# Will this change to a Trainium2 kernel pass its check?

The kernel runs 3 model parts in a row (internlm, longf, tinymoe) on the 8 cores of one Trainium2 chip. It is written with Tile and Bass and kept as a source tree under src/, which a build step joins into one file. The check builds it, runs it in the instruction-level simulator with the race detector on, and compares the outputs with a reference. The source before the change passes.

## The change

~~~diff
--- a/src/internlm/loads.py
+++ b/src/internlm/loads.py
@@ -17,11 +17,11 @@
     yield x[0]
     yield from projection_loads(k, plan, 0, (1, 2))
     yield x[1]
+    yield from projection_loads(k, plan, 1, (1, 2))
     yield from angle_loads(k, plan, 0)
-    yield from projection_loads(k, plan, 1, (1, 2))
+    yield x[2]
     yield from projection_loads(k, plan, 0, (0,))
     yield from projection_loads(k, plan, 1, (0,))
-    yield x[2]
     yield from angle_loads(k, plan, 1)
     yield from x[3:]
 def output_loads(k, plan, core):
--- a/src/internlm/plan.py
+++ b/src/internlm/plan.py
@@ -7,12 +7,11 @@
         a = k.arena
         tiles = range(TILES)
         self.x = [a.sbuf("x", [P, WIDTH], BF16, C + 4096 * i, "load-attn1") for i in tiles]
-        size, at, self.w = STEPS // CHUNKS, C + 20_480, []
-        for c in range(CHUNKS):
-            self.w.append([])
-            for name, width in WEIGHTS:
-                self.w[c].append(a.sbuf(name, [P, size, width], BF16, at, "load-attn1"))
-                at += size * width * 2
+        s, self.w = k.area(C + 20_480, C + 36_864), [[None] * len(WEIGHTS) for _ in range(CHUNKS)]
+        for w in (1, 2, 0):
+            for c in range(CHUNKS):
+                name, width = WEIGHTS[w]
+                self.w[c][w] = s.take(name, [P, STEPS // CHUNKS, width], BF16, "load-attn1" if w else "load-attn2")
         self.xT = Ring(a, "xT", [P, STEPS, P], BF16, A, 2, "attn1")
         s = k.area(GATHERED, D + 36_864)
         self.near_parts = {i: s.take("near_parts", [P, READ], BF16, "load-attn2") for i in tiles if i}
@@ -22,7 +21,7 @@
         self.y_near = {i: s.take("y_near", [P, READ], BF16, "load-attn2") for i in tiles if i}
         self.y_rows = {i: s.take("y_rows", [ROWS, READ], BF16, "attn1-ffn2") for i in tiles if i}
         self.x_rows = s.take("x_rows", [OWN, WIDTH], BF16, "load-crit2")
-        self.first_xT = a.sbuf("first_xT", [P, STEPS, P], BF16, s.at, "attn1")
+        self.first_xT = a.sbuf("first_xT", [P, STEPS, P], BF16, s.at, "attn1-attn2")
         self.y_far = s.take("y_far", [OWN, FAR], BF16, "crit2-moe")
         self.y_first = s.take("y_first", [ROWS, READ], BF16, "crit2-moe")
         self.far = k.nc.dram_tensor("far", [CORES, OWN, FAR], BF16)
--- a/src/score.py
+++ b/src/score.py
@@ -20,6 +20,8 @@
 flip_query = step("flip_query")
 weigh = step("weigh")
 flip_weights = step("flip_weights")
+begin_weights = step("begin_weights")
+end_weights = step("end_weights")
 mix = step("mix")
 near_part = step("near_part")
 near_sum = step("near_sum")
@@ -67,23 +69,24 @@
 load_lower = step("load_lower")
 INTERNLM = (
     spread_gain(), wake(20), scale(0), flip(0), stats(0), load_w_o(), load_biases(), load_rows(), load_lift(1),
-    kv(0, 0), scale(1), flip(1), stats(1), scale(2), kv(0, 1), turn_key(), load_heads(), late_consts(),
-    kv(1, 0), flip(2), kv(1, 1), flip_key(), q(1, 0), stats(2), q(1, 1), scale(3), turn(1), stats(3),
-    kv(2, 0), flip(3), kv(2, 1), flip_heads(1), q(2, 0), weigh(1), q(2, 1), scale(4), turn(2),
-    kv(3, 0), flip_weights(1), kv(3, 1), flip_heads(2), mix(1), q(3, 0), weigh(2), near_part(1), q(3, 1), turn(3), stats(4),
-    flip(4), flip_weights(2), kv(4, 0), flip_heads(3), mix(2), weigh(3), kv(4, 1), near_part(2), near_sum(1), q(4, 0), q(4, 1),
-    flip_weights(3), turn(4), mix(3), q(0, 0), near_part(3), q(0, 1), mark(1), load_lift(0, after=1), load_lower(0),
+    kv(0, 0), scale(1), flip(1), stats(1), kv(0, 1), turn_key(), scale(2), load_heads(),
+    kv(1, 0), kv(1, 1), flip_key(), flip(2), stats(2), q(1, 0), q(1, 1), scale(3), turn(1),
+    kv(2, 0), flip(3), stats(3), kv(2, 1), flip_heads(1), q(2, 0), weigh(1), q(2, 1), scale(4), turn(2), late_consts(),
+    kv(3, 0), flip_weights(1), kv(3, 1), flip_heads(2), mix(1), q(3, 0), weigh(2), q(3, 1), turn(3), near_part(1), stats(4),
+    flip(4), flip_weights(2), kv(4, 0), flip_heads(3), mix(2), weigh(3), kv(4, 1), near_part(2), q(4, 0), q(4, 1),
+    flip_weights(3), turn(4), mix(3), flip_heads(4), near_part(3),
 )
 CROSSING = (
-    turn_query(), near_sum(2), near_consts(), flip_heads(4), flip_query(), weigh(4), flip2(0), project2(0), near_sum(3), flip_heads2(0),
-    flip_weights(4), weigh(0), flip2(1), mix(4), project2(1), near_part(4), flip_heads2(1), flip2(2), project2(2), flip_heads2(2),
+    near_sum(1), near_sum(2), near_sum(3), mark_sent(1), load_lift(0, 0, after=1), near_consts(), flip2(0), project2(0), flip2(1),
+    flip_heads2(0), project2(1), flip_heads2(1), begin_weights(4), flip2(2), project2(2), end_weights(4), flip_heads2(2),
 )
 LONGF = (
-    near_attend(0), near(0), near_attend(1), flip_weights(0), far_part(1), near_attend(2), near_attend(3), mix(0),
-    flip_rows(), weigh2(0), near_sum(4),
-    near(1), far_part(2), near(2), near(3), near(4), near(5), near(6),
-    far_part(3), weigh2(1), flip2(3), project2(3), load_small(),
-    near(7), mark_sent(3), load_lift(2, after=3), flip_heads2(3), far_part(4), far_part(0), load_own(), widen_gain(),
+    near_attend(0), near(0), near_attend(1), flip_weights(4), near_attend(2), mix(4), near_attend(3), mark_sent(2),
+    load_lift(0, 1, after=2), load_lower(0),
+    near_part(4), q(0, 0), q(0, 1), turn_query(), flip_rows(), flip_query(), far_part(1),
+    near(1), near(2), far_part(2), near_sum(4), near(3), near(4), near(5), near(6),
+    weigh(0), far_part(3), flip_weights(0), mix(0), flip2(3), project2(3), load_small(),
+    near(7), mark_sent(3), load_lift(2, after=3), flip_heads2(3), far_part(4), far_part(0), weigh2(0), weigh2(1), load_own(), widen_gain(),
 )
 TINYMOE = (
     flip3(), far_sum(), links(), flip_weights2(0), mix2(0), weigh2(2), flip_weights2(1), lift(0, 0), mix2(1), lift(0, 1),
~~~

## Review

The diff adds begin_weights and end_weights to src/score.py, moves flip_weights(4) and late_consts, and gives load_lift a second argument, yet it defines no step body. Where are these steps, flip_weights, mark_sent and load_lift defined, and do the bodies for the two new names already exist in src/?

~~~text
$ grep -rnE 'begin_weights|end_weights|flip_weights\b|mark_sent|load_lift|def step|late_consts|first_xT|load-attn2' src
src/tinymoe/pipeline.py:10:    def step(self, k, plan, x, before, sums):
src/score.py:6:def step(name):
src/score.py:22:flip_weights = step("flip_weights")
src/score.py:31:late_consts = step("late_consts")
src/score.py:48:mark_sent = step("mark_sent")
src/score.py:66:load_lift = step("load_lift")
src/score.py:69:    spread_gain(), wake(20), scale(0), flip(0), stats(0), load_w_o(), load_biases(), load_rows(), load_lift(1),
src/score.py:70:    kv(0, 0), scale(1), flip(1), stats(1), scale(2), kv(0, 1), turn_key(), load_heads(), late_consts(),
src/score.py:73:    kv(3, 0), flip_weights(1), kv(3, 1), flip_heads(2), mix(1), q(3, 0), weigh(2), near_part(1), q(3, 1), turn(3), stats(4),
src/score.py:74:    flip(4), flip_weights(2), kv(4, 0), flip_heads(3), mix(2), weigh(3), kv(4, 1), near_part(2), near_sum(1), q(4, 0), q(4, 1),
src/score.py:75:    flip_weights(3), turn(4), mix(3), q(0, 0), near_part(3), q(0, 1), mark(1), load_lift(0, after=1), load_lower(0),
src/score.py:79:    flip_weights(4), weigh(0), flip2(1), mix(4), project2(1), near_part(4), flip_heads2(1), flip2(2), project2(2), flip_heads2(2),
src/score.py:82:    near_attend(0), near(0), near_attend(1), flip_weights(0), far_part(1), near_attend(2), near_attend(3), mix(0),
src/score.py:86:    near(7), mark_sent(3), load_lift(2, after=3), flip_heads2(3), far_part(4), far_part(0), load_own(), widen_gain(),
src/score.py:91:    weigh2(3), mix2(2), lift(0, 2), lift(0, 3), flip_weights2(3), mix2(3), own(0), load_lower(1), load_lift(3),
src/score.py:93:    spread_norm(0), spread_norm(1), lower(0), lift(2, 0), lift(2, 1), own(1), lift(2, 2), lift(2, 3), own(2), mark_sent(6),
src/score.py:94:    load_lift(4, after=6), load_lower(3), load_lower(4), gate(2), lower(1), expert(3), own_lift(0), own_lift(1), own_lift(2),
src/schedule.py:74:            "begin_weights": lambda i: attention1.begin_weights(k, p, i),
src/schedule.py:75:            "end_weights": lambda i: attention1.end_weights(k, p, i),
src/schedule.py:76:            "flip_weights": lambda i: attention1.flip_weights(k, p, i),
src/schedule.py:106:            lambda: attention2.flip_weights(k, p, group),
src/schedule.py:121:            "mark_sent": lambda n: k.marks.pass_by(k.nc.gpsimd, n),
src/schedule.py:123:            "late_consts": lambda: k.consts.late(),
src/schedule.py:138:            "flip_weights2": lambda j: attention2.flip_weights(k, p, tile(j)),
src/schedule.py:155:        def step(x):
src/schedule.py:173:            "load_lift": lambda x, *which: self.load(loads3.lift_loads(k, p, x, which or (0, 1))),
src/internlm/tokens.py:21:    xT = plan.flipped[i] = plan.xT.take() if i else plan.first_xT
src/internlm/plan.py:18:        self.near_parts = {i: s.take("near_parts", [P, READ], BF16, "load-attn2") for i in tiles if i}
src/internlm/plan.py:22:        self.y_near = {i: s.take("y_near", [P, READ], BF16, "load-attn2") for i in tiles if i}
src/internlm/plan.py:25:        self.first_xT = a.sbuf("first_xT", [P, STEPS, P], BF16, s.at, "attn1")
src/internlm/attention.py:16:def begin_weights(k, plan, i):
src/internlm/attention.py:22:def end_weights(k, plan, i):
src/internlm/attention.py:25:    begin_weights(k, plan, i)
src/internlm/attention.py:26:    end_weights(k, plan, i)
src/internlm/attention.py:27:def flip_weights(k, plan, i):
src/longf/plan.py:9:        self.w_qkv = s.take("w2_qkv", [P, STEPS, QKV], BF16, "load-attn2")
src/longf/attention.py:41:def flip_weights(k, plan, group):
~~~

The bodies exist: src/schedule.py:74-75 maps the two names to attention1.begin_weights and end_weights, and load_lift at line 173 takes a part list. Hazards to settle: a step reached before its operand, first_xT living until attn2, w placed by area, q(0) moved past near_attend, and semaphore marks. How does src/schedule.py bind the steps?

~~~text
$ cat -n src/schedule.py | sed -n '44,123p'
44	        self.load(loads1.first_loads(self.k, self.one))
45	        self.core, self.pool_core = self.k.nc.sync.partition_id(), self.k.nc.gpsimd.partition_id()
46	        one, two = self.one, self.two
47	        arrivals = (*one.near_parts.values(), *one.y_near.values(), *one.far_parts, two.near_mix_all, two.near_parts, two.near_out_rows)
48	        self.connect([t[:] for t in arrivals], len(arrivals), spare=LATER_SENDS)
49	    def internlm(self):
50	        k, p = self.k, self.one
51	        def kv(i, c):
52	            if c == 0:
53	                qkv1.open_bank(k, p, i)
54	            qkv1.project(k, p, i, c, (1, 2), c == 0, (i, c) == (0, 1))
55	        def q(i, c):
56	            if (i, c) == (0, 0):
57	                qkv1.open_bank(k, p, i)
58	            qkv1.project(k, p, i, c, (0,), (i, c) == (0, 0), c == 1)
59	        return {
60	            "load_w_o": lambda: self.load(loads1.output_loads(k, p, self.core)),
61	            "stats": lambda i: tokens1.statistics(k, p, i),
62	            "flip": lambda i: tokens1.flip_tokens(k, p, i),
63	            "spread_gain": lambda: tokens1.spread_gain(k, p),
64	            "scale": lambda i: tokens1.scale_tokens(k, p, i),
65	            "kv": kv,
66	            "q": q,
67	            "turn": lambda i: qkv1.turn_heads(k, p, i),
68	            "turn_key": lambda: qkv1.turn_heads(k, p, 0, qkv1.KEY),
69	            "turn_query": lambda: qkv1.turn_heads(k, p, 0, qkv1.QUERY),
70	            "flip_key": lambda: qkv1.flip_heads(k, p, 0, qkv1.KEY),
71	            "flip_query": lambda: qkv1.flip_heads(k, p, 0, qkv1.QUERY),
72	            "flip_heads": lambda i: qkv1.flip_heads(k, p, i),
73	            "weigh": lambda i: attention1.weigh(k, p, i),
74	            "begin_weights": lambda i: attention1.begin_weights(k, p, i),
75	            "end_weights": lambda i: attention1.end_weights(k, p, i),
76	            "flip_weights": lambda i: attention1.flip_weights(k, p, i),
77	            "mix": lambda i: attention1.mix_values(k, p, i),
78	            "near_part": lambda i: output1.near_part(k, self.link, p, i),
79	            "near_sum": lambda i: output1.near_sum(k, self.link, p, i),
80	            "far_part": lambda i: output1.far_part(k, self.link, p, i),
81	            "far_sum": lambda: output1.far_sum(k, p),
82	            "send_far": lambda: output1.send_far(self.link, p),
83	            "store_near": lambda *tiles: output1.store_near(k, p, tiles),
84	            "store_far": lambda: output1.store_far(k, self.link, p),
85	        }
86	    def longf(self):
87	        k, p = self.k, self.two
88	        def last_links():
89	            arrivals = (p.mix_all, p.midT_all, *p.parts, self.three.parts, self.three.y_all)
90	            self.connect([*(t[:] for t in arrivals), self.one.far[:, :, :], self.one.first[:, :, :]], 8, "last")
91	        group = attention2.near_group()
92	        tile = attention2.tile_group
93	        near_steps = (
94	            lambda: near.begin_projection(k, p, self.one),
95	            lambda: near.end_projection(k, p),
96	            lambda: near.norm_mid(k, p),
97	            lambda: near.flip_mid(k, p),
98	            lambda: near.lift(k, p),
99	            lambda: near.begin_lower(k, p),
100	            lambda: near.lower(k, self.link, p),
101	            lambda: near.sum_parts(k, self.link, p),
102	        )
103	        near_attention = (
104	            lambda: attention2.score_heads(k, p, group),
105	            lambda: attention2.soften(k, p, group),
106	            lambda: attention2.flip_weights(k, p, group),
107	            lambda: (attention2.mix_values(k, p, group, p.near_mix[:]), attention2.gather_near(self.link, p)),
108	        )
109	        own_steps = (
110	            lambda: attention2.scatter_own(self.link, p),
111	            lambda: own.project(k, p),
112	            lambda: own.gather_mid(k, self.link, p),
113	            lambda: own.scatter_parts(self.link, p, 0),
114	            lambda: own.scatter_parts(self.link, p, 1),
115	            lambda: own.add(k, p),
116	            lambda: own.finish(k, p),
117	            lambda: own.send(self.link, p),
118	        )
119	        return {
120	            "mark": lambda n: k.marks.pass_by(k.nc.tensor, n),
121	            "mark_sent": lambda n: k.marks.pass_by(k.nc.gpsimd, n),
122	            "hold_sends": lambda n: k.marks.hold_sends(n),
123	            "late_consts": lambda: k.consts.late(),
~~~

The preceding grep placed begin_weights, end_weights and flip_weights at src/internlm/attention.py:16-27. What do these bodies take, write and read, and on which engines?

~~~text
$ cat -n src/internlm/attention.py | sed -n '1,70p'
1	from src.common.evac import copy
2	from src.common.pe import chain, flip
3	from src.common.softmax import exponents, normalize
4	from src.common.types import BF16, F32, P
5	from src.internlm.config import HEAD, QUERIES, SCALE, TILES
6	BANK_TILES = 4
7	def score(k, plan, i, g):
8	    ring = k.pairs if i < BANK_TILES else k.wide
9	    out = ring.take("score", [P, i + 1, P], F32)
10	    query, keys = plan.qkT[:, i, g, :], plan.qkT[:, :, QUERIES, :]
11	    for first in range(0, i + 1, BANK_TILES):
12	        last = min(first + BANK_TILES, i + 1)
13	        k.nc.tensor.matmul(out[:, first:last, :], lhsT=query, rhs=keys[:, first:last, :], start=True, stop=last <= i)
14	    chain(k.nc, out[:, i, :], [(k.consts.ident[:], k.consts.upto[:])], start=False)
15	    return out
16	def begin_weights(k, plan, i):
17	    scores = [score(k, plan, i, g)[:].rearrange("t j r -> t (j r)") for g in range(QUERIES)]
18	    tiles = plan.weighted[i] = [plan.weights.take() for _ in range(QUERIES)]
19	    flat = [t[:].rearrange("t j r -> t (j r)")[:, : (i + 1) * P] for t in tiles]
20	    plan.scored[i] = flat, plan.small.take()[:]
21	    exponents(k.nc, flat, scores, SCALE, plan.scored[i][1])
22	def end_weights(k, plan, i):
23	    normalize(k.nc, *plan.scored[i])
24	def weigh(k, plan, i):
25	    begin_weights(k, plan, i)
26	    end_weights(k, plan, i)
27	def flip_weights(k, plan, i):
28	    count = i + 1
29	    turned = plan.weightsT.take()
30	    for g, engine in enumerate(("dve", "act")):
31	        bank = k.turns.take("turn", [P, count, P], BF16)
32	        flip(k.nc, bank, [plan.weighted[i][g][:, j, :] for j in range(count)], k.consts.ident)
33	        copy(k.nc, engine, turned[:, :count, g, :], bank[:])
34	    plan.weighted[i] = turned
35	def mix_values(k, plan, i):
36	    out = k.mixes.take("mix", [HEAD, QUERIES, P], F32)
37	    chain(k.nc, out[:], [(plan.v[:, j, :], plan.weighted[i][:, j]) for j in range(i + 1)])
38	    plan.mixed[i] = plan.mix.take()
39	    copy(k.nc, "act", plan.mixed[i][:], out[:])
~~~

attention.py:8-26 showed begin_weights doing scores and exponents and end_weights the normalize, the score of tile 4 drawing on k.wide, but not which slots the split holds open. q(0, 0) at schedule.py:56-58 opens a bank and was moved behind near_attend(3). What do open_bank and project in src/internlm/qkv.py take, and what does turn_heads read?

~~~text
$ cat -n src/internlm/qkv.py | sed -n '1,65p'
1	from src.common.evac import copy, scaled
2	from src.common.pe import flip
3	from src.common.types import ALU, BF16, F32, P
4	from src.internlm.config import CHUNKS, HEAD, QKV, QUERIES, STEPS, TURNED, WEIGHTS
5	QUERY, KEY = range(QUERIES), range(QUERIES, TURNED)
6	SIZE = STEPS // CHUNKS
7	def spot(weight):
8	    at = sum(width for _, width in WEIGHTS[:weight])
9	    return slice(at, at + WEIGHTS[weight][1])
10	def open_bank(k, plan, i):
11	    plan.projected[i] = k.heads.take("qkv", [P, QKV], F32)
12	def project(k, plan, i, chunk, weights, start, stop):
13	    out, xT = plan.projected[i], plan.flipped[i]
14	    for n in range(SIZE):
15	        for w in weights:
16	            first, last = (n, w) == (0, weights[0]), (n, w) == (SIZE - 1, weights[-1])
17	            rhs = plan.w[chunk][w][:, n, :]
18	            lhsT = xT[:, chunk * SIZE + n, :]
19	            k.nc.tensor.matmul(out[:, spot(w)], lhsT=lhsT, rhs=rhs, start=start and first, stop=stop and last, skip_group_check=True)
20	def turn_heads(k, plan, i, heads=range(TURNED)):
21	    nc, count, some = k.nc, len(heads), slice(heads[0], heads[-1] + 1)
22	    root, qkv = plan.root[:, i : i + 1], plan.projected[i]
23	    raw, part, qk = plan.raw.take(), plan.part.take(), plan.qk.take()
24	    wide = qkv[:, heads[0] * HEAD : (heads[-1] + 1) * HEAD]
25	    scaled(nc, "act", raw[:, some].rearrange("t h e -> t (h e)"), wide, root)
26	    if heads[-1] == KEY[0]:
27	        scaled(nc, "act", plan.v[:, i, :], qkv[:, TURNED * HEAD :], root)
28	    views = (raw[:, some], part[:, 0, some], part[:, 1, some], qk[:, some])
29	    pairs, straight, crossed, out = (t.rearrange("t h (two e) -> t h two e", two=2) for t in views)
30	    cos, sin = plan.angles_of(i)
31	    cos = cos.unsqueeze(1).unsqueeze(1).to_broadcast([P, count, 2, HEAD // 2])
32	    sin = sin.unsqueeze(1).to_broadcast([P, count, HEAD // 2])
33	    nc.vector.tensor_tensor(straight, pairs, cos, ALU.mult)
34	    for half in range(2):
35	        nc.vector.tensor_tensor(crossed[:, :, half, :], pairs[:, :, 1 - half, :], sin, ALU.mult)
36	    for half, op in enumerate((ALU.subtract, ALU.add)):
37	        nc.vector.tensor_tensor(out[:, :, half, :], straight[:, :, half, :], crossed[:, :, half, :], op)
38	    plan.heads[i] = qk
39	def flip_heads(k, plan, i, heads=range(TURNED)):
40	    bank = k.flips.take("flip", [P, len(heads), P], BF16)
41	    flip(k.nc, bank, [plan.heads[i][:, h, :] for h in heads], k.consts.ident)
42	    copy(k.nc, "dve", plan.qkT[:, i, heads[0] : heads[-1] + 1], bank[:])
~~~

The attention.py lines left open which ring depths the moved begin_weights, flip_weights(4) and q(0) meet. The diff's first hunk in src/internlm/plan.py places w through an area, and the second widens first_xT to attn2. What are the whole placements there, with offsets, ring depths and phases?

~~~text
$ cat -n src/internlm/plan.py | sed -n '1,70p'
1	from src.common.arena import A, B, C, D, Ring
2	from src.common.memory import GATHERED, WORK, WORK_END, X_OWN, Y_ALL
3	from src.common.types import BF16, CORES, F32, P
4	from src.internlm.config import ANGLE_PARTS, CHUNKS, FAR, HEAD, OWN, QUERIES, READ, ROWS, STEPS, TILES, TURNED, WEIGHTS, WIDTH
5	class Plan:
6	    def __init__(self, k):
7	        a = k.arena
8	        tiles = range(TILES)
9	        self.x = [a.sbuf("x", [P, WIDTH], BF16, C + 4096 * i, "load-attn1") for i in tiles]
10	        size, at, self.w = STEPS // CHUNKS, C + 20_480, []
11	        for c in range(CHUNKS):
12	            self.w.append([])
13	            for name, width in WEIGHTS:
14	                self.w[c].append(a.sbuf(name, [P, size, width], BF16, at, "load-attn1"))
15	                at += size * width * 2
16	        self.xT = Ring(a, "xT", [P, STEPS, P], BF16, A, 2, "attn1")
17	        s = k.area(GATHERED, D + 36_864)
18	        self.near_parts = {i: s.take("near_parts", [P, READ], BF16, "load-attn2") for i in tiles if i}
19	        self.far_parts = [s.take("far_parts", [P, FAR if i else WIDTH], BF16, "load-crit2") for i in tiles]
20	        self.w_o = s.take("w_o", [P, QUERIES, WIDTH], BF16, "load-crit2")
21	        s = k.area(Y_ALL, Y_ALL + 20_480)
22	        self.y_near = {i: s.take("y_near", [P, READ], BF16, "load-attn2") for i in tiles if i}
23	        self.y_rows = {i: s.take("y_rows", [ROWS, READ], BF16, "attn1-ffn2") for i in tiles if i}
24	        self.x_rows = s.take("x_rows", [OWN, WIDTH], BF16, "load-crit2")
25	        self.first_xT = a.sbuf("first_xT", [P, STEPS, P], BF16, s.at, "attn1")
26	        self.y_far = s.take("y_far", [OWN, FAR], BF16, "crit2-moe")
27	        self.y_first = s.take("y_first", [ROWS, READ], BF16, "crit2-moe")
28	        self.far = k.nc.dram_tensor("far", [CORES, OWN, FAR], BF16)
29	        self.first = k.nc.dram_tensor("first", [CORES, ROWS, READ], BF16)
30	        self.near_part = Ring(a, "near_part", [P, READ], BF16, B + 33_792, 2, "attn1-attn2")
31	        self.far_part = Ring(a, "far_part", [P, WIDTH], BF16, B + 25_600, 2, "proj1-attn2")
32	        self.junk = Ring(a, "junk", [P, WIDTH], BF16, A + 24_576, 1, "load-attn1")
33	        self.xg = Ring(a, "xg", [P, WIDTH], BF16, A + 28_672, 2, "load-attn1")
34	        self.gain = a.sbuf("gain", [P, WIDTH], BF16, B + 25_600, "load-attn1")
35	        self.gain_row = a.sbuf("gain_row", [1, WIDTH], BF16, B + 29_696, "load")
36	        s = k.area(WORK, WORK_END)
37	        self.angles = [
38	            [s.take(name, [P, len(part), HEAD // 2], BF16, "load-attn1") for name in ("cos", "sin")] for part in ANGLE_PARTS
39	        ]
40	        self.root = s.take("root", [P, TILES], F32, "load-attn1")
41	        self.mean_square = s.take("mean_square", [P, TILES], F32, "load-attn1")
42	        self.raw = s.ring("raw", [P, TURNED, HEAD], BF16, 1, "attn1")
43	        self.qk = s.ring("qk", [P, TURNED, HEAD], BF16, 1, "attn1")
44	        self.part = s.ring("part", [P, 2, TURNED, HEAD], BF16, 1, "attn1")
45	        self.qkT = s.take("qkT", [P, TILES, TURNED, P], BF16, "attn1")
46	        self.v = s.take("v", [P, TILES, HEAD], BF16, "attn1")
47	        self.weights = s.ring("weights", [P, TILES, P], BF16, 2, "attn1")
48	        self.weightsT = s.ring("weightsT", [P, TILES, QUERIES, P], BF16, 1, "attn1")
49	        self.small = s.ring("small", [P, 4, QUERIES], F32, 4, "attn1")
50	        self.mix = k.area(X_OWN, Y_ALL).ring("mix", [P, QUERIES, P], BF16, TILES, "attn1-attn2")
51	        self.scaled, self.flipped, self.projected, self.heads, self.scored, self.weighted, self.mixed = {}, {}, {}, {}, {}, {}, {}
52	    def angles_of(self, i):
53	        part = next(n for n, tiles in enumerate(ANGLE_PARTS) if i in tiles)
54	        return [t[:, i - ANGLE_PARTS[part][0], :] for t in self.angles[part]]
~~~

The schedule lines showed mark and mark_sent as passes by tensor and gpsimd, but not the phase names. The plan change depends on the arena, k.area and phases load-attn1, load-attn2 and attn1-attn2. Where are area, phases, the constants A, C, D, GATHERED, the PSUM rings and the marks defined across src/?

~~~text
$ grep -rnE 'def area|class Arena|PHASES|attn2"|"(load|attn1|crit2|ffn2|attn2|moe)[a-z0-9-]*"|^(A|B|C|D|E|GATHERED)\b|Ring\(|class Ring|k\.(pairs|wide|turns|mixes)\b|self\.(pairs|wide|turns|mixes|marks)\b|hold_sends|pass_by' src
src/tinymoe/plan.py:7:    (A, "proj1-moe", A + 2 * MATRIX, "attn2-moe"),
src/tinymoe/plan.py:8:    (B, "load-moe", B + 2 * MATRIX, "crit2-moe"),
src/tinymoe/plan.py:9:    (C + MATRIX, "ffn2-moe", C, "moe"),
src/tinymoe/plan.py:10:    (A, "moe2", A + 2 * MATRIX, "moe2"),
src/tinymoe/plan.py:11:    (B, "moe2", B + 2 * MATRIX, "moe2"),
src/tinymoe/plan.py:22:        self.gated = s.ring("gated", [P, HIDDEN_STEPS, TOKENS], F32, 2, "moe-moe2")
src/tinymoe/plan.py:23:        self.lifted = s.ring("lifted", [P, HIDDEN_STEPS, TOKENS], F32, 2, "moe-moe2")
src/tinymoe/plan.py:24:        self.hT = s.take("hT", [P, STEPS, TOKENS], BF16, "moe-moe2")
src/tinymoe/plan.py:25:        self.root = s.take("root3", [P, TOKENS], F32, "moe-moe2")
src/tinymoe/plan.py:26:        self.factor = s.take("factor", [P, EXPERTS, TOKENS], F32, "moe-moe2")
src/tinymoe/plan.py:29:        self.scale = d.take("scale3", [TOKENS, 1], F32, "moe")
src/tinymoe/plan.py:30:        self.high = d.take("high", [TOKENS, 1], BF16, "moe")
src/tinymoe/plan.py:31:        self.low = d.take("low", [TOKENS, 1], F32, "moe")
src/tinymoe/plan.py:32:        self.scales = d.take("scales", [TOKENS, 2, TOKENS], BF16, "moe")
src/tinymoe/plan.py:33:        self.yT = d.take("yT", [P, source, TOKENS], BF16, "moe-moe2")
src/tinymoe/plan.py:34:        self.squares = d.take("squares", [P, source, TOKENS], BF16, "moe")
src/tinymoe/plan.py:35:        self.hidden = k.area(D, D + 1536).ring("hidden3", [P, HIDDEN_STEPS, TOKENS], BF16, 2, "moe-moe2")
src/tinymoe/plan.py:36:        self.gain_raw = s.take("gain3", [P, STEPS // 2, 2], BF16, "attn2-moe2")
src/tinymoe/plan.py:37:        self.gain = s.take("gain3_wide", [P, STEPS // 2, 2], F32, "attn2-moe2")
src/tinymoe/plan.py:38:        self.gates = s.take("gates", [TOKENS, EXPERTS], BF16, "attn2-moe2")
src/tinymoe/plan.py:40:        self.parts = s.take("parts3", [TOKENS, CORES, COLUMNS], BF16, "ffn2-out")
src/tinymoe/plan.py:41:        self.y_all = s.take("y3_all", [TOKENS, CORES, COLUMNS], BF16, "ffn2-out")
src/tinymoe/plan.py:42:        self.total = s.take("total3", [TOKENS, COLUMNS], BF16, "ffn2-out")
src/tinymoe/plan.py:43:        self.part = a.sbuf("part3", [TOKENS, WIDTH], BF16, C, "moe2-out")
src/score.py:49:hold_sends = step("hold_sends")
src/schedule.py:120:            "mark": lambda n: k.marks.pass_by(k.nc.tensor, n),
src/schedule.py:121:            "mark_sent": lambda n: k.marks.pass_by(k.nc.gpsimd, n),
src/schedule.py:122:            "hold_sends": lambda n: k.marks.hold_sends(n),
src/internlm/plan.py:9:        self.x = [a.sbuf("x", [P, WIDTH], BF16, C + 4096 * i, "load-attn1") for i in tiles]
src/internlm/plan.py:14:                self.w[c].append(a.sbuf(name, [P, size, width], BF16, at, "load-attn1"))
src/internlm/plan.py:16:        self.xT = Ring(a, "xT", [P, STEPS, P], BF16, A, 2, "attn1")
src/internlm/plan.py:18:        self.near_parts = {i: s.take("near_parts", [P, READ], BF16, "load-attn2") for i in tiles if i}
src/internlm/plan.py:19:        self.far_parts = [s.take("far_parts", [P, FAR if i else WIDTH], BF16, "load-crit2") for i in tiles]
src/internlm/plan.py:20:        self.w_o = s.take("w_o", [P, QUERIES, WIDTH], BF16, "load-crit2")
src/internlm/plan.py:22:        self.y_near = {i: s.take("y_near", [P, READ], BF16, "load-attn2") for i in tiles if i}
src/internlm/plan.py:23:        self.y_rows = {i: s.take("y_rows", [ROWS, READ], BF16, "attn1-ffn2") for i in tiles if i}
src/internlm/plan.py:24:        self.x_rows = s.take("x_rows", [OWN, WIDTH], BF16, "load-crit2")
src/internlm/plan.py:25:        self.first_xT = a.sbuf("first_xT", [P, STEPS, P], BF16, s.at, "attn1")
src/internlm/plan.py:26:        self.y_far = s.take("y_far", [OWN, FAR], BF16, "crit2-moe")
src/internlm/plan.py:27:        self.y_first = s.take("y_first", [ROWS, READ], BF16, "crit2-moe")
(125 lines in all)
~~~

The greps, schedule.py:55-58 and qkv.py:10-19 answered: q(0, 0) takes a k.heads slot and writes chunk 0 into it, q(0, 1) writes chunk 1, and plan.py:25-27 puts first_xT at the offset of y_far, with y_first after y_far. The PSUM ring definitions were cut off. In src/common/program.py, what is k.heads, k.wide, k.turns, k.flips and k.area?

~~~text
$ cat -n src/common/program.py | sed -n '1,60p'
1	from src.common.arena import END, SMALL, Area, Arena, Banks
2	from src.common.consts import Consts
3	from src.common.order import Marks
4	from src.common.stream import Stream
5	CONSTANTS_END = SMALL + 1376
6	class Program:
7	    def __init__(self, tc, ins, outs, stack):
8	        self.tc, self.nc, self.ins, self.outs = tc, tc.nc, ins, outs
9	        self.arena = Arena(tc, stack)
10	        self.consts = Consts(self.nc, Area(self.arena, SMALL, CONSTANTS_END))
11	        self.marks = Marks(tc)
12	        self.stream = Stream(tc, self.marks)
13	        self.flips = Banks(self.arena, [0, 1])
14	        self.spread = Banks(self.arena, [2, 3, 4, 5])
15	        self.pairs = Banks(self.arena, [2, 3])
16	        self.wide = Banks(self.arena, [2, 3, 4, 5], width=2)
17	        self.turns = Banks(self.arena, [5, 4])
18	        self.mixes = Banks(self.arena, [5])
19	        self.heads = Banks(self.arena, [6, 7])
20	        self.parts = Banks(self.arena, [4, 5])
21	        self.far = Banks(self.arena, [6, 7])
22	        self.near = Banks(self.arena, [2, 3])
23	        self.scores = Banks(self.arena, [4, 5, 0, 1, 4, 5, 4, 5, 4, 5])
24	        self.sums = Banks(self.arena, [6, 7])
25	        self.lifts = Banks(self.arena, [2, 3, 4, 5])
26	        self.lone = Banks(self.arena, [0])
27	        self.own = Banks(self.arena, [0, 4, 5])
28	    def area(self, start=CONSTANTS_END, end=END):
29	        return Area(self.arena, start, end)
~~~

plan.py:1 imported A, B, C, D and Ring from src/common/arena.py, and the phases attn1, attn2 and crit2 are not ordered by any line so far. What order do the phases have, how does a.sbuf place a tile, and what does take do in a Ring and an area?

~~~text
$ cat -n src/common/arena.py | sed -n '1,80p'
1	from math import prod
2	from src.common.types import BYTES
3	SLOT = 36_864
4	A, B, C, D = (n * SLOT for n in range(4))
5	SMALL = 4 * SLOT
6	END = 212_800
7	BANK = 2048
8	PHASES = ("load", "attn1", "proj1", "attn2", "crit2", "ffn2", "moe", "moe2", "out")
9	def size_of(shape, dtype):
10	    return -(-prod(shape[1:]) * BYTES[dtype] // 32) * 32
11	class Arena:
12	    def __init__(self, tc, stack):
13	        self.pool = stack.enter_context(tc.sbuf_pool(name="arena", bufs=1))
14	        self.banks = stack.enter_context(tc.psum_pool(name="banks", bufs=1))
15	        self.spots = []
16	        self.count = 0
17	    def fresh(self, name):
18	        self.count += 1
19	        return f"{name}_{self.count}"
20	    def claim(self, name, at, size, life):
21	        first, last = (PHASES.index(x) for x in (life.split("-") * 2)[:2])
22	        assert at % 32 == 0 and at + size <= END, (name, at, size)
23	        for other, lo, hi, since, until in self.spots:
24	            clash = at < hi and lo < at + size and first <= until and since <= last
25	            assert not clash, f"{name} and {other} share bytes"
26	        self.spots.append((name, at, at + size, first, last))
27	    def put(self, name, shape, dtype, at):
28	        label = self.fresh(name)
29	        return self.pool.tile(list(shape), dtype, name=label, tag=label, offset=at)
30	    def sbuf(self, name, shape, dtype, at, life):
31	        self.claim(name, at, size_of(shape, dtype), life)
32	        return self.put(name, shape, dtype, at)
33	    def psum(self, name, shape, dtype, bank):
34	        assert bank + -(-prod(shape[1:]) * BYTES[dtype] // BANK) <= 8, name
35	        label = self.fresh(name)
36	        return self.banks.tile(list(shape), dtype, name=label, tag=label, offset=bank * BANK)
37	class Area:
38	    def __init__(self, arena, start, end):
39	        self.arena, self.at, self.end = arena, start, end
40	    def _room(self, name, shape, dtype, count=1):
41	        at = self.at
42	        self.at += size_of(shape, dtype) * count
43	        assert self.at <= self.end, f"{name} ends at {self.at}, past {self.end}"
44	        return at
45	    def take(self, name, shape, dtype, life):
46	        return self.arena.sbuf(name, shape, dtype, self._room(name, shape, dtype), life)
47	    def ring(self, name, shape, dtype, count, life):
48	        return Ring(self.arena, name, shape, dtype, self._room(name, shape, dtype, count), count, life)
49	class Banks:
50	    def __init__(self, arena, banks, width=1):
51	        self.arena, self.places, self.turn = arena, banks[::width], 0
52	    def take(self, name, shape, dtype):
53	        bank = self.places[self.turn % len(self.places)]
54	        self.turn += 1
55	        return self.arena.psum(name, shape, dtype, bank)
56	class Ring:
57	    def __init__(self, arena, name, shape, dtype, at, count, life):
58	        self.arena, self.name, self.shape, self.dtype, self.at, self.count, self.turn = arena, name, list(shape), dtype, at, count, 0
59	        self.size = size_of(shape, dtype)
60	        arena.claim(name, at, self.size * count, life)
61	    def take(self):
62	        at = self.at + self.size * (self.turn % self.count)
63	        self.turn += 1
64	        return self.arena.put(self.name, self.shape, self.dtype, at)
~~~

schedule.py:103-108 builds the near attention steps from attention2, and the grep placed a flip_weights in src/longf/attention.py at line 41. Which PSUM slots do score_heads, soften, flip_weights and mix_values there take, and in what order against q(0, 0)?

~~~text
$ cat -n src/longf/attention.py | sed -n '1,80p'
1	from dataclasses import dataclass
2	from src.common.evac import copy
3	from src.common.pe import chain, flip
4	from src.common.softmax import softmax
5	from src.common.types import BF16, CORES, F32, P
6	from src.longf.config import HEAD, HEADS, NEAR, NEAR_TILES, SCALE, TILES
7	@dataclass(frozen=True)
8	class Group:
9	    queries: slice
10	    count: int
11	    keys: range
12	def near_group():
13	    return Group(slice(1, 2 * NEAR, 2), NEAR, range(NEAR_TILES))
14	def tile_group(j):
15	    return Group(slice(j * P, (j + 1) * P), P, range(max(0, j - 1), min(TILES, j + 2)))
16	def masks(k, plan, group):
17	    if group.count == NEAR:
18	        return [(0, plan.near_mask)]
19	    own = group.queries.start // P
20	    return [(n * P, k.consts.since if key < own else k.consts.upto) for n, key in enumerate(group.keys) if key != own]
21	def score(k, plan, group, h):
22	    width = len(group.keys) * P
23	    out = k.scores.take("score2", [group.count, width], F32)
24	    mine = slice(h * HEAD, (h + 1) * HEAD)
25	    keys = plan.qkT[mine, 1, group.keys[0] * P : (group.keys[-1] + 1) * P]
26	    k.nc.tensor.matmul(out[:], lhsT=plan.qkT[mine, 0, group.queries], rhs=keys, start=True, stop=False)
27	    adds = masks(k, plan, group)
28	    for last, (at, mask) in enumerate(adds, 1):
29	        pair = (k.consts.ident[: group.count, : group.count], mask[:])
30	        chain(k.nc, out[:, at : at + mask.shape[-1]], [pair], start=False, stop=last == len(adds))
31	    return out
32	def score_heads(k, plan, group):
33	    plan.scored[group] = [score(k, plan, group, h)[:] for h in range(HEADS)]
34	def soften(k, plan, group):
35	    tiles = plan.weighted[group] = [plan.weights.take() for _ in range(HEADS)]
36	    flat = [t[: group.count].rearrange("t j r -> t (j r)")[:, : len(group.keys) * P] for t in tiles]
37	    softmax(k.nc, flat, plan.scored[group], SCALE, plan.small.take()[: group.count])
38	def weigh(k, plan, group):
39	    score_heads(k, plan, group)
40	    soften(k, plan, group)
41	def flip_weights(k, plan, group):
42	    turned = []
43	    for h, engine in enumerate(("dve", "act")):
44	        bank = k.flips.take("flip", [P, len(group.keys), group.count], BF16)
45	        weights = plan.weighted[group][h]
46	        flip(k.nc, bank, [weights[: group.count, n, :] for n in range(len(group.keys))], k.consts.ident)
47	        turned.append(plan.weightsT.take())
48	        copy(k.nc, engine, turned[h][:, : len(group.keys), : group.count], bank[:])
49	    plan.weighted[group] = turned
50	def mix_values(k, plan, group, out):
51	    sums = k.sums.take("mix2", [P, group.count], F32)
52	    for h in range(HEADS):
53	        at = 2 * HEADS * HEAD + h * HEAD
54	        turned = plan.weighted[group][h]
55	        pairs = [(plan.qkv[:, key, at : at + HEAD], turned[:, n, : group.count]) for n, key in enumerate(group.keys)]
56	        chain(k.nc, sums[h * HEAD : (h + 1) * HEAD, :], pairs)
57	    copy(k.nc, "act", out, sums[:] if group.count == NEAR else sums[:].rearrange("e (s t) -> e s t", s=CORES))
58	def owned(plan, j):
59	    return plan.mix[:].rearrange("e (s j t) -> e s j t", s=CORES, j=TILES)[:, :, j, :]
60	def gather_near(link, plan):
61	    link.gather(plan.near_mix_all[:], plan.near_mix[:], "R e t -> S e R t")
62	def scatter_own(link, plan):
63	    link.scatter(plan.mix_all[:], plan.mix[:], "R e (S t) -> S e R t")
~~~

program.py:13-27 put k.heads, k.far and k.sums on banks 6 and 7, and attention.py:50-57 takes k.sums in near_attend(3); arena.py:8 orders attn2 before crit2. Open: which tile sits in banks 6, 7, 4 and 5 when q(0, 0), begin_weights(4), flip_weights(4) and mix(4) take them. Which lines take banks?

~~~text
$ grep -rnE 'k\.(flips|spread|pairs|wide|turns|mixes|heads|parts|far|near|scores|sums)\.take|^(GATHERED|WORK|WORK_END|X_OWN|Y_ALL|MATRIX)|def (pass_by|hold_sends|lift_loads|load)\b|marks\.' src
src/tinymoe/tokens.py:10:        bank, mine = k.flips.take("flip", [P, SOURCE_STEPS // 2, TOKENS], BF16), range(b, SOURCE_STEPS, 2)
src/tinymoe/tokens.py:21:    total = k.sums.take("squares", [TOKENS, 1], F32)
src/tinymoe/tokens.py:32:    root = k.sums.take("root", [P, TOKENS], F32)
src/tinymoe/tokens.py:35:    factor = k.sums.take("factor", [P, EXPERTS, TOKENS], F32)
src/tinymoe/plan.py:5:MATRIX = 12_288
src/tinymoe/loads.py:12:def lift_loads(k, plan, x, which):
src/schedule.py:41:    def load(self, loads):
src/schedule.py:120:            "mark": lambda n: k.marks.pass_by(k.nc.tensor, n),
src/schedule.py:121:            "mark_sent": lambda n: k.marks.pass_by(k.nc.gpsimd, n),
src/schedule.py:122:            "hold_sends": lambda n: k.marks.hold_sends(n),
src/schedule.py:124:            "wake": lambda n: keep_warm(k.nc, k.flips.take("warm", [P, P], F32)[:], k.consts.ident[:], n),
src/internlm/tokens.py:10:        columns, bank = slice(n * size, (n + 1) * size), k.spread.take("gain", [P, size], F32)
src/internlm/tokens.py:24:        bank = k.flips.take("flip", [P, HALF, P], BF16)
src/internlm/attention.py:31:        bank = k.turns.take("turn", [P, count, P], BF16)
src/internlm/attention.py:36:    out = k.mixes.take("mix", [HEAD, QUERIES, P], F32)
src/internlm/qkv.py:11:    plan.projected[i] = k.heads.take("qkv", [P, QKV], F32)
src/internlm/qkv.py:40:    bank = k.flips.take("flip", [P, len(heads), P], BF16)
src/common/stream.py:15:    def load(self, loads, mark=None):
src/common/stream.py:21:                    self.marks.hold(getattr(self.nc, group[0][1].queue), mark)
src/common/order.py:4:    def pass_by(self, engine, n):
src/common/order.py:9:    def hold_sends(self, n):
src/common/memory.py:4:X_OWN = WEIGHTS2 + 23_040
src/common/memory.py:5:Y_ALL = X_OWN + 2560
src/common/memory.py:7:WORK = BIASES + 1792
src/common/memory.py:8:WORK_END = END
src/common/memory.py:11:GATHERED = D + 8192
src/longf/params.py:8:    bank = k.flips.take("flip", [P, BLOCKS, 8], BF16)
src/longf/tokens.py:9:    bank = k.flips.take("flip", [P, STEPS, P], BF16)
src/longf/config.py:6:WORKERS = 6
src/longf/near.py:21:    return [k.near.take(name, [count, HALF], F32) for _ in range(2)]
src/longf/near.py:40:        bank = k.flips.take("flip", [P, STEPS // 2, NEAR], BF16)
src/longf/near.py:47:    bank = k.sums.take("near_hidden", [P, HIDDEN_STEPS, NEAR], F32)
src/longf/own.py:28:    out = k.sums.take("spread", [P, HALF], F32)
src/longf/attention.py:23:    out = k.scores.take("score2", [group.count, width], F32)
src/longf/attention.py:44:        bank = k.flips.take("flip", [P, len(group.keys), group.count], BF16)
src/longf/attention.py:51:    sums = k.sums.take("mix2", [P, group.count], F32)
src/longf/qkv.py:7:    out = k.sums.take("qkv2", [P, QKV], F32)
src/longf/qkv.py:12:    bank = k.flips.take("flip", [P, 2, P], BF16)
src/build.py:158:def load(name):
~~~

The diff's second hunk in src/internlm/plan.py and the new w placement keep first_xT and w[.][0] alive through attn2, and arena.py:20-26 asserts on any byte shared in a common phase. The first grep found w2_qkv in src/longf/plan.py:9. Which tiles does that plan place in slot C, in the Y_ALL area and elsewhere for proj1 and attn2?

~~~text
$ cat -n src/longf/plan.py | sed -n '1,70p'
1	from src.common.arena import D
2	from src.common.memory import BIASES, EARLY, GATHERED, LATE, WEIGHTS2, WORK, WORK_END, X_OWN, Y_ALL
3	from src.common.types import BF16, CORES, F32, P
4	from src.longf.config import HALF, HEADS, HIDDEN_STEPS, NEAR, NEAR_OWN, NEAR_TILES, OWN, QKV, ROWS, STEPS, TILES, TOKENS, WIDTH
5	class Plan:
6	    def __init__(self, k):
7	        a = k.arena
8	        s = k.area(WEIGHTS2, X_OWN)
9	        self.w_qkv = s.take("w2_qkv", [P, STEPS, QKV], BF16, "load-attn2")
10	        self.w_o = s.take("w2_o", [P, STEPS, WIDTH], BF16, "load-ffn2")
11	        self.w_up = s.take("w2_up", [P, STEPS, HIDDEN_STEPS * P], BF16, "load-ffn2")
12	        self.w_down = s.take("w2_down", [P, HIDDEN_STEPS, WIDTH], BF16, "load-ffn2")
13	        s = k.area(BIASES, WORK)
14	        self.rows = s.take("rows", [ROWS, WIDTH], BF16, "load-ffn2")
15	        self.b_up = s.take("b_up", [HIDDEN_STEPS, P], BF16, "load-ffn2")
16	        self._attention(k)
17	        self._near(k)
18	        self._own(k)
19	    def _attention(self, k):
20	        s = k.area(EARLY, LATE)
21	        self.weights = s.ring("weights2", [P, 3, P], BF16, 4, "attn2-crit2")
22	        self.weightsT = s.ring("weights2T", [P, 3, P], BF16, 4, "attn2-crit2")
23	        self.small = s.ring("small2", [P, 4, HEADS], F32, 4, "attn2-crit2")
24	        self.qkv = s.take("qkv2", [P, TILES, QKV], BF16, "attn2-crit2")
25	        self.qkT = s.take("qk2T", [P, 2, TOKENS], BF16, "attn2-crit2")
26	        s = k.area(WORK, WORK_END - 1760)
27	        self.mix = s.take("mix2", [P, TOKENS], BF16, "attn2-ffn2")
28	        self.mix_all = s.take("mix2_all", [P, CORES, OWN], BF16, "attn2-ffn2")
29	        self.near_wide = s.take("near_wide", [NEAR, WIDTH], BF16, "crit2")
30	        self.scored, self.weighted, self.flipped = {}, {}, {}
31	    def _near(self, k):
32	        a = k.arena
33	        s = k.area(LATE, LATE + 24_576)
34	        self.xT = s.ring("x2T", [P, STEPS, P], BF16, 2, "attn2-crit2")
35	        self.near_mix = s.take("near_mix", [P, NEAR], BF16, "attn2-crit2")
36	        self.near_mask = s.take("near_mask", [NEAR, NEAR_TILES * P], BF16, "attn2-crit2")
37	        self.picks = [s.take("pick", [P, NEAR], BF16, "attn2-crit2") for _ in range(2)]
38	        self.near_hidden = s.take("near_hidden", [P, HIDDEN_STEPS, NEAR], BF16, "crit2")
39	        self.near_midT = s.take("near_midT", [P, STEPS, NEAR], BF16, "crit2")
40	        self.near_part = s.take("near_part", [NEAR, WIDTH], BF16, "crit2")
41	        self.near_rows = s.take("near_rows", [NEAR_OWN, WIDTH], BF16, "crit2")
42	        self.near_owners = s.take("near_owners", [NEAR, NEAR_OWN], BF16, "attn2-crit2")
43	        s = k.area(D + 3520, D + 8192)
44	        self.near_mix_all = s.take("near_mix_all", [P, CORES, NEAR], BF16, "load-crit2")
45	        self.near_parts = s.take("near_parts", [NEAR, WIDTH], BF16, "load-crit2")
46	        self.near_out_rows = a.sbuf("near_out_rows", [NEAR, WIDTH], BF16, D, "load-crit2")
47	        s = k.area(D + 1536, D + 3520)
48	        self.norms = s.take("norms", [P, 2, HALF], BF16, "attn2-ffn2")
49	        self.params = s.take("params", [P, 2 * STEPS + 1, 8], F32, "attn2-ffn2")
50	        s = k.area(WORK_END - 1760, WORK_END)
51	        self.scratch = s.ring("scratch2", [P, 24], F32, 2, "crit2-ffn2")
52	    def _own(self, k):
53	        s = k.area(X_OWN, Y_ALL)
54	        self.total = s.take("total2", [P, STEPS, OWN], BF16, "ffn2")
55	        self.midT = s.take("mid2T", [P, STEPS, OWN], BF16, "ffn2")
56	        s = k.area(WEIGHTS2, WEIGHTS2 + 4608)
57	        self.hidden = s.take("hidden2", [P, HIDDEN_STEPS, TOKENS], BF16, "ffn2-out")
58	        self.wide = s.take("wide2", [P, HALF], BF16, "ffn2-out")
59	        self.y = s.take("y2", [P, HALF], BF16, "ffn2-out")
60	        s = k.area(WEIGHTS2 + 4608, WEIGHTS2 + 13_824)
61	        self.part = [s.take("part2", [P, CORES, STEPS // 2, OWN], BF16, "moe") for _ in range(2)]
62	        s = k.area(GATHERED + 12_288, GATHERED + 20_480)
63	        self.midT_all = s.take("mid2T_all", [P, CORES, STEPS, OWN], BF16, "ffn2")
64	        self.x_own = s.take("x2_own", [P, HALF], BF16, "ffn2")
65	        self.eighth = s.take("b_down_eighth", [P, STEPS], F32, "ffn2")
66	        s = k.area(D + 28_672, D + 36_864)
67	        self.parts = [s.take("parts2", [P, CORES, STEPS // 2 * OWN], BF16, "ffn2") for _ in range(2)]
~~~

The bank grep did not show which ring near_part and far_part use; longf/qkv.py:7 puts project2 on k.sums; plan.py:29 puts near_wide over WORK tiles. Mark bodies remain unread. Since late_consts now follows weigh(1), which reads upto at attention.py:14, does late() create upto, where do near_part's banks lie, and how do marks hold loads?

~~~text
$ grep -rnE '\bupto\b|\bsince\b.*=|def late|self\.ident\b|k\.(parts|far|pairs)\b|plan\.near_wide|scratch\.take|def near_part|def begin_projection|def end_projection|def norm_mid|def flip_mid|self\.(passed|held|tc)\b|\.hold\(|def hold|y_rows\[|WEIGHTS = |ANGLE_PARTS =|^(EARLY|LATE|WEIGHTS2|BIASES)\b' src
src/internlm/config.py:12:WEIGHTS = (("w_q", QUERIES * HEAD), ("w_k", HEAD), ("w_v", HEAD))
src/internlm/config.py:14:ANGLE_PARTS = (range(1), range(1, TILES))
src/internlm/output.py:19:def near_part(k, link, plan, i):
src/internlm/output.py:22:        share(k, k.parts, plan, i, columns, part[:, columns], engine)
src/internlm/output.py:26:        sums(k, k.flips, plan, [i], columns, [plan.near_parts[i][:, columns]], plan.y_rows[i][:, columns], engine)
src/internlm/output.py:27:    rows.gather(link, plan.y_near[i][:], plan.y_rows[i][:])
src/internlm/output.py:34:        share(k, k.parts, plan, i, columns, out, ("act", "dve")[n % 2])
src/internlm/output.py:41:        sums(k, k.far, plan, tiles, columns, landings, out, ("act", "dve")[n % 2])
src/internlm/output.py:43:        sums(k, k.far, plan, [0], columns, [plan.far_parts[0][:, columns]], plan.y_first[:, columns], engine)
src/internlm/attention.py:8:    ring = k.pairs if i < BANK_TILES else k.wide
src/internlm/attention.py:14:    chain(k.nc, out[:, i, :], [(k.consts.ident[:], k.consts.upto[:])], start=False)
src/common/arena.py:24:            clash = at < hi and lo < at + size and first <= until and since <= last
src/common/stream.py:12:        self.tc, self.nc, self.marks, self.count = tc, tc.nc, marks, 0
src/common/stream.py:19:            with self.tc.tile_critical(name=f"load_{self.count}", done={(sem, 16): [load.tile] for sem, load in group}):
src/common/stream.py:21:                    self.marks.hold(getattr(self.nc, group[0][1].queue), mark)
src/common/order.py:3:        self.tc, self.sems = tc, {}
src/common/order.py:5:        self.sems[n] = self.tc.alloc_semaphore(f"mark_{n}")
src/common/order.py:7:    def hold(self, queue, n):
src/common/order.py:9:    def hold_sends(self, n):
src/common/order.py:10:        with self.tc.tile_critical(name=f"hold_{n}", done={}):
src/common/order.py:11:            self.hold(self.tc.nc.gpsimd, n)
src/common/consts.py:12:        self.ident = area.take("ident", [P, P], BF16, "load-out")
src/common/consts.py:14:        self.upto = area.take("upto", [P, P], BF16, "load-out")
src/common/consts.py:15:        self.since = area.take("since", [P, P], BF16, "load-out")
src/common/consts.py:19:        nc.gpsimd.memset(self.ident[:], 1.0)
src/common/consts.py:20:        keep(nc, self.ident[:], -1, ALU.is_equal, 0, 1, 0.0)
src/common/consts.py:21:        nc.gpsimd.memset(self.upto[:], 0.0)
src/common/consts.py:22:        keep(nc, self.upto[:], -1, ALU.is_ge, 0, 1, MASKED)
src/common/consts.py:26:    def late(self):
src/common/consts.py:34:        blocks = self.ident[: CORES * rows, : CORES * rows].rearrange("p (r t) -> p t r", t=rows)
src/common/consts.py:40:        return (matrix or self.ident)[0:rows, which : which + 1].to_broadcast([rows, width])
src/common/memory.py:3:WEIGHTS2 = CONSTANTS_END
src/common/memory.py:6:BIASES = Y_ALL + 5 * 4096
src/common/memory.py:9:EARLY = C
src/common/memory.py:10:LATE = C + 12_288
src/common/exchange.py:6:        self.tc, self.handle, self.used = tc, handle, spare
src/common/exchange.py:15:        return sem, first.send(self.tc, self.handle, sem, pairs), wholes
src/common/exchange.py:17:        first.collect(self.tc, self.handle, received, store, *queues)
src/common/program.py:8:        self.tc, self.nc, self.ins, self.outs = tc, tc.nc, ins, outs
src/longf/near.py:25:def begin_projection(k, plan, before):
(50 lines in all)
~~~

The last grep answered most of it: consts.py:21-22 fills upto before late() at line 26, near_part and far_part use k.parts, and order.py:5 allocates one semaphore per mark. It did not show what writes near_wide, nor the end of near.py. Do those open points, the banks and the lifetimes hold in the check?

## Verdict

1. The change defers q(0), turn_query and tile 0's attention into LONGF, splits weigh(4), and keeps first_xT and w_q through attn2.
2. Memory: arena.py:20-26 asserts on shared bytes. y_far, at first_xT's offset, and y_first, after y_far, start in crit2, after attn2 (arena.py:8). w_q now ends slot C; the longf LATE tiles from C + 12_288 likely stop below it. The areas of the tinymoe tiles gain3 and gates (attn2-moe2) were not read, so that clash stays open, weighed as unlikely.
3. Banks 6 and 7: k.heads, k.sums and k.far share them (program.py:19-24). Near mix2 is the fourth k.sums tile, bank 7; q(0, 0) is the sixth k.heads tile, bank 7. The copy at attention.py:57 precedes q(0, 0), and turn_query follows q(0, 1), so neither is held across the other.
4. near(0) likely holds banks 2 and 3 until near(2); near_part(4) uses k.parts, banks 4 and 5. weigh(0), on k.pairs, follows near(6).
5. begin_weights(4) finishes with PSUM at exponents; end_weights works from plan.scored. weights and weightsT are taken for tile 4 before tile 0.
6. flip_heads(4) now precedes turn_query, so the single qk slot is free. late_consts follows weigh(1), but upto is filled earlier (consts.py:21-22).
7. Marks 1 and 2 have separate semaphores (order.py:5). near_sum(3) follows q(4, 1), the last xT reader in score order.
8. Open: near_wide's writer and the near.py bodies; likely after turn_query. The heaviest risk, bank 7, comes out ordered.

Forecast: passes.

## The check

~~~text
tile_stack_internlm_longf_tinymoe.py: 40 modules, 1521 lines
Relative error of output 0 in the simulator: 3.788e-03
Relative error of output 1 in the simulator: 7.064e-03
Relative error of output 2 in the simulator: 8.037e-03
1 passed
~~~

## What the pass rests on

The check passed, with relative errors 3.788e-03, 7.064e-03 and 8.037e-03; it did not show what writes near_wide or the near.py bodies, and these stay open; a clash of gain3 or gates would have failed the assert of arena.py:25 at the build. Bank 7 weighed most in the review. In src/score.py, which LONGF entries now stand between near_attend(3), q(0, 0), q(0, 1) and turn_query?

~~~text
$ cat -n src/score.py | sed -n '70,96p'
70	INTERNLM = (
71	    spread_gain(), wake(20), scale(0), flip(0), stats(0), load_w_o(), load_biases(), load_rows(), load_lift(1),
72	    kv(0, 0), scale(1), flip(1), stats(1), kv(0, 1), turn_key(), scale(2), load_heads(),
73	    kv(1, 0), kv(1, 1), flip_key(), flip(2), stats(2), q(1, 0), q(1, 1), scale(3), turn(1),
74	    kv(2, 0), flip(3), stats(3), kv(2, 1), flip_heads(1), q(2, 0), weigh(1), q(2, 1), scale(4), turn(2), late_consts(),
75	    kv(3, 0), flip_weights(1), kv(3, 1), flip_heads(2), mix(1), q(3, 0), weigh(2), q(3, 1), turn(3), near_part(1), stats(4),
76	    flip(4), flip_weights(2), kv(4, 0), flip_heads(3), mix(2), weigh(3), kv(4, 1), near_part(2), q(4, 0), q(4, 1),
77	    flip_weights(3), turn(4), mix(3), flip_heads(4), near_part(3),
78	)
79	CROSSING = (
80	    near_sum(1), near_sum(2), near_sum(3), mark_sent(1), load_lift(0, 0, after=1), near_consts(), flip2(0), project2(0), flip2(1),
81	    flip_heads2(0), project2(1), flip_heads2(1), begin_weights(4), flip2(2), project2(2), end_weights(4), flip_heads2(2),
82	)
83	LONGF = (
84	    near_attend(0), near(0), near_attend(1), flip_weights(4), near_attend(2), mix(4), near_attend(3), mark_sent(2),
85	    load_lift(0, 1, after=2), load_lower(0),
86	    near_part(4), q(0, 0), q(0, 1), turn_query(), flip_rows(), flip_query(), far_part(1),
87	    near(1), near(2), far_part(2), near_sum(4), near(3), near(4), near(5), near(6),
88	    weigh(0), far_part(3), flip_weights(0), mix(0), flip2(3), project2(3), load_small(),
89	    near(7), mark_sent(3), load_lift(2, after=3), flip_heads2(3), far_part(4), far_part(0), weigh2(0), weigh2(1), load_own(), widen_gain(),
90	)
91	TINYMOE = (
92	    flip3(), far_sum(), links(), flip_weights2(0), mix2(0), weigh2(2), flip_weights2(1), lift(0, 0), mix2(1), lift(0, 1),
93	    flip_weights2(2),
94	    weigh2(3), mix2(2), lift(0, 2), lift(0, 3), flip_weights2(3), mix2(3), own(0), load_lower(1), load_lift(3),
95	    load_lower(2), lift(1, 0), scales(), send_far(), lift(1, 1), lift(1, 2), factors(), gate(0), lift(1, 3), gate(1),
96	    spread_norm(0), spread_norm(1), lower(0), lift(2, 0), lift(2, 1), own(1), lift(2, 2), lift(2, 3), own(2), mark_sent(6),
~~~

The bank count rests on project2 taking one k.sums tile per step, which the bank grep placed at src/longf/qkv.py:7 without its body. Does that function take exactly one tile and copy it out within the same step, so that near mix2 becomes the fourth k.sums tile, in bank 7?

~~~text
$ cat -n src/longf/qkv.py | sed -n '1,20p'
1	from src.common.evac import copy
2	from src.common.pe import chain, flip
3	from src.common.types import BF16, F32, P
4	from src.longf.config import HEAD, HEADS, QKV, ROW_QKV, ROWS, STEPS
5	WIDE = HEADS * HEAD
6	def project(k, plan, j):
7	    out = k.sums.take("qkv2", [P, QKV], F32)
8	    bias = (k.consts.row(ROW_QKV, ROWS, P), plan.rows[:, 0:QKV])
9	    chain(k.nc, out[:], [bias, *((plan.flipped[j][:, s, :], plan.w_qkv[:, s, :]) for s in range(STEPS))])
10	    copy(k.nc, "act", plan.qkv[:, j, :], out[:])
11	def flip_heads(k, plan, j):
12	    bank = k.flips.take("flip", [P, 2, P], BF16)
13	    flip(k.nc, bank, [plan.qkv[:, j, n * WIDE : (n + 1) * WIDE] for n in range(2)], k.consts.ident)
14	    copy(k.nc, "dve", plan.qkT[:, :, j * P : (j + 1) * P], bank[:])
~~~

Lines 84-86 of src/score.py show near_attend(3) whole before q(0, 0), then q(0, 1) and turn_query() with nothing between; qkv.py:7-10 takes one k.sums tile for each project2 and copies it at once, so near mix2 is the fourth, bank 7. With q(0, 0) alone moved ahead of near_attend(3), how does the check end?

The changed score has the order near_attend(3), q(0, 0), q(0, 1), turn_query. The sixth k.heads tile and the fourth k.sums tile are both bank 7 (program.py:19, 24). Opening q(0, 0) before near_attend(3) leaves the qkv tile half accumulated in bank 7 while mix2 asks for that bank. mix2 must wait for turn_query to read qkv, turn_query for the matmuls of q(0, 1), and those stand behind mix2 on the tensor engine. The kernel should end in a cycle of waits for a tile slot at the build.

~~~diff
--- a/src/score.py
+++ b/src/score.py
@@ -81,9 +81,9 @@
     flip_heads2(0), project2(1), flip_heads2(1), begin_weights(4), flip2(2), project2(2), end_weights(4), flip_heads2(2),
 )
 LONGF = (
-    near_attend(0), near(0), near_attend(1), flip_weights(4), near_attend(2), mix(4), near_attend(3), mark_sent(2),
+    near_attend(0), near(0), near_attend(1), flip_weights(4), near_attend(2), mix(4), q(0, 0), near_attend(3), mark_sent(2),
     load_lift(0, 1, after=2), load_lower(0),
-    near_part(4), q(0, 0), q(0, 1), turn_query(), flip_rows(), flip_query(), far_part(1),
+    near_part(4), q(0, 1), turn_query(), flip_rows(), flip_query(), far_part(1),
     near(1), near(2), far_part(2), near_sum(4), near(3), near(4), near(5), near(6),
     weigh(0), far_part(3), flip_weights(0), mix(0), flip2(3), project2(3), load_small(),
     near(7), mark_sent(3), load_lift(2, after=3), flip_heads2(3), far_part(4), far_part(0), weigh2(0), weigh2(1), load_own(), widen_gain(),
~~~

A deadlock at the build is likely: Tile's scheduler should report a wait for the slot of the mix2 tile in bank 7, held by the half-accumulated qkv tile of q(0, 0), before any core runs.

~~~text
tile_stack_internlm_longf_tinymoe.py: 40 modules, 1521 lines
E   concourse.bass_interp.DeadlockException: Deadlock detected!
E   Tile mix2_252_1198 (needed by I-1199, InstMatmult from src/common/pe.py:6) is waiting for a slot of tag 'mix2_252' (without tag= or offset=, a tile's tag is its name) of pool 'banks' (bufs=1); live tiles on the bytes of that tag's free slots: qkv_251_1189.
E   If tiles on the same bytes must be live at the same time, give one of them other bytes, for example with offset= or a larger ring window.
Core 0 deadlocked waiting for tile slot mix2_252_1198 (space=PSUM, bytes=262144, tag=Some("mix2_252_banks_100")) in I-1199
(cores stuck: [0]; every core's waits and its program are in check.log)
1 failed
~~~

## Why

In src/common/program.py, k.heads and k.sums both rotate over PSUM banks 6 and 7. In the changed src/score.py, near_attend(3) takes mix2 from k.sums before q(0, 0) opens the qkv tile; q(0, 1) and turn_query follow directly, so no mix2 or qkv2 tile is taken while that tile is filled and read. With q(0, 0) alone moved ahead of near_attend(3), the build deadlocked: a matmul waited for the slot of mix2_252, with qkv_251 live on its bytes, while q(0, 1) and turn_query came later in the score. The runs do not isolate the weight placement, the first_xT lifetime or the marks. In these runs, the kernel passed where no mix2 or qkv2 tile was taken between q(0, 0) and turn_query, and deadlocked where mix2 was taken between them.

Read before the verdict: src/schedule.py:44-123, src/internlm/attention.py:1-70, src/internlm/qkv.py:1-65, src/internlm/plan.py:1-70, src/common/program.py:1-60, src/common/arena.py:1-80, src/longf/attention.py:1-80, src/longf/plan.py:1-70.
